# Will this change to a Trainium2 kernel pass its check?

The kernel runs 3 model parts in a row (pythia1b, helium, granmoe) on the 8 cores of one Trainium2 chip. It is written with Tile and Bass and kept as a source tree under src/, which a build step joins into one file. The check builds it, runs it in the instruction-level simulator with the race detector on, and compares the outputs with a reference. The source before the change passes.

## The change

~~~diff
--- a/src/common/exchange.py
+++ b/src/common/exchange.py
@@ -57,6 +57,13 @@
     port = _open(k, name, after)
     inst = k.pool.remote_sem_update_broadcast(port.arrived, port.sent)
     port.total = inst.ins.remote_sem_inc()
+def probe(k, name, *after):
+    from concourse import mybir
+    k.hold(k.pool, *after)
+    by = mybir.InstRemoteDMABroadcastHostgenTriggerAnt.BY_STORE
+    for r in range(1, 8):
+        sem = k.tc.alloc_semaphore(f"probe_{name}_{r}")
+        k.pool.remote_sem_update_broadcast(sem, signals=tuple(((core ^ r, by),) for core in range(NODE_CORES)))
 def scatter(k, name, send, recv, *after):
     _send(k, name, recv, send, after, rearrange="R p S t -> S p R t")
 def lane_of(ap, lane):
--- a/src/pythia1b/second.py
+++ b/src/pythia1b/second.py
@@ -22,6 +22,7 @@
             d = 2 * i + lane
             mlp.down_tiles(k, [d], 1, slice(0, HALF), 4 + i % 4, k.a["send_b"][:, d : d + 1, :])
         exchange.scatter(k, f"part_b{lane}", lane_of(k.a["send_b"], lane), k.a[f"recv_b{lane}"], k.now("act"))
+        exchange.probe(k, f"b{lane}", *([k.loaded["h_up_hi1"]] if lane else []))
 def turn_keys(k):
     transposed = [prepare.transpose_keys(k, group, bank) for group, bank in enumerate(KEY_BANKS)]
     k.hold(k.dve, k.weights_folded)
@@ -54,5 +55,6 @@
         yield from mlp.down_steps(k, tiles, 0, LATE_TOKENS, bank, k.a["send_late"][:, d : tiles.stop, :], step=2)
 def send_late(k, *after):
     exchange.scatter(k, "part_late", both_lanes(k.a["send_late"]), k.a["recv_late"], *after)
+    exchange.probe(k, "pl")
     k.down_done = k.now("pe")
 
--- a/src/schedule.py
+++ b/src/schedule.py
@@ -108,10 +108,13 @@
     exchange.signal(k, "read", k.kept, *k.squared, k.h_in_ready[1, 7])
     h_body.gate_and_up(k)
     exchange.signal(k, "gated", k.gate_up_done)
+    exchange.probe(k, "gu")
     prepare.clear_parts(k)
     second.place_late_first(k)
     h_body.down_first(k)
+    exchange.probe(k, "hd", k.loaded["h_down6"])
     exchange.gather(k, "x", k.a["send_x"], k.a["recv_x"], k.shared, arrival(k, "read"))
+    exchange.probe(k, "x")
 def end_of_layer_two(k):
     k.stream.feed(g_load.values(k))
     take(h_body.down_lane(k, 0))
@@ -125,6 +128,7 @@
     g_body.decode(k, lane_1)
     second.send_late(k, k.late_parts, arrival(k, "gated"))
     exchange.scatter(k, "part_z", k.a["g_part"].rearrange("p (s c) -> p s c", s=CORES), k.a["recv_part"], k.part_z, arrival(k, "x"))
+    exchange.probe(k, "pz")
     exchange.to_root(k, [from_first_columns(k, f"rows_h{n}", k.pieces_h[n]) for n in range(2)])
     g_finish.sum_parts(k)
     g_body.late_rows(k)
~~~

## Review

The diff adds exchange.probe, which allocates seven semaphores per call and broadcasts to them without any visible waiter. This look reads src/common/exchange.py around that hunk. How do _open, signal and scatter allocate their semaphores, order the sends and count the arrivals?

~~~text
$ cat -n src/common/exchange.py | sed -n '1,80p'
1	from typing import NamedTuple
2	from concourse.libnrt import PhysicalAddress
3	from concourse.replica_groups import get_dma_mask_from_physical, logical_to_physical_core_id
4	from src.common.order import Mark
5	from src.common.shapes import CORES, OWN
6	NODE_CORES, ALL_ENGINES = 128, 16
7	class Port:
8	    def __init__(self, k, name):
9	        self.arrived, self.sent = (k.tc.alloc_semaphore(f"{kind}_{name}") for kind in ("arrived", "sent"))
10	        self.total, self.own = 0, k.pool.remote_dma_broadcast_local_sem_inc
11	def _open(k, name, after):
12	    port = k.ports[name] = Port(k, name)
13	    k.hold(k.pool, *after)
14	    return port
15	def _send(k, name, out, in_, after, **pattern):
16	    port = _open(k, name, after)
17	    inst = k.pool.remote_dma_broadcast_einops(out, in_, port.arrived, port.sent, **pattern)
18	    port.total = inst.ins.remote_sem_inc()
19	class Job(NamedTuple):
20	    name: str
21	    transfers: list
22	    after: tuple
23	    from_root: bool = True
24	def to_root(k, jobs):
25	    ports = [Port(k, job.name) for job in jobs]
26	    for port, job in zip(ports, jobs):
27	        senders = range(0 if job.from_root else 1, CORES)
28	        port.total, port.own = sum(_engines(r) for r in senders) * len(job.transfers), ALL_ENGINES * len(job.transfers)
29	        k.ports[job.name] = port
30	    for arm in k.pool.switch_core_id(n=NODE_CORES):
31	        rank = arm.logical % CORES
32	        root = PhysicalAddress.from_phys(logical_to_physical_core_id(arm.logical - rank))
33	        mask = get_dma_mask_from_physical(arm.pa.phys, root.phys)
34	        assert mask.bit_count() == _engines(rank)
35	        for port, job in zip(ports, jobs):
36	            for mark in job.after:
37	                k.pool.wait_ge(mark.sem, mark.value)
38	            sent = 0
39	            if rank or job.from_root:
40	                for to, source in job.transfers:
41	                    k.pool.remote_dma(to(rank), source, port.arrived, port.sent, root.pnc, root.rid, mask)
42	                    sent += _engines(rank)
43	            if rank:
44	                k.pool.sem_inc(port.arrived, port.total)
45	            if sent < port.own:
46	                k.pool.sem_inc(port.sent, port.own - sent)
47	def all_sent(k):
48	    for name in k.ports:
49	        k.hold(k.pool, sent(k, name))
50	def _engines(rank):
51	    return ALL_ENGINES if rank < CORES // 2 else 8
52	def arrival(k, name):
53	    return Mark(k.ports[name].arrived, k.ports[name].total, None)
54	def sent(k, name):
55	    return Mark(k.ports[name].sent, k.ports[name].own, None)
56	def signal(k, name, *after):
57	    port = _open(k, name, after)
58	    inst = k.pool.remote_sem_update_broadcast(port.arrived, port.sent)
59	    port.total = inst.ins.remote_sem_inc()
60	def scatter(k, name, send, recv, *after):
61	    _send(k, name, recv, send, after, rearrange="R p S t -> S p R t")
62	def lane_of(ap, lane):
63	    return ap.rearrange("p (i j) t -> p j i t", j=2)[:, lane]
64	def both_lanes(ap):
65	    return ap.rearrange("p (i j) t -> p i (j t)", j=2)
66	def gather(k, name, mine, every, *after):
67	    _send(k, name, every, mine, after, repeat="R p f -> S p R f")
68	def row_transfer(piece, rows):
69	    return lambda rank: rows[:, rank * OWN : (rank + 1) * OWN], piece
~~~

Lines 7-14 and 56-59 show a Port taking two semaphores, with k.hold on k.pool ahead of the broadcast; probe keeps no Port, and all_sent at 47-49 waits only on k.ports. Hazards so far: a signals argument that the library rejects, semaphore numbers running out, the remote queue filling, and a blocked k.pool. Where is remote_sem_update_broadcast defined, and where is BY_STORE handled?

~~~text
$ grep -rnE 'def remote_sem_update_broadcast|BY_STORE|HostgenTrigger|def remote_sem_inc' lib/concourse
(library or docs, not printed)
~~~

lib/concourse/tile.py line 1256 defines the collective form of the call, line 115 shows a one-peer signals table like that of probe, and lib/concourse/open_sends.py line 162 tests BY_STORE. This look reads tile.py from line 1250. What does the call do with signals?

~~~text
$ cat -n lib/concourse/tile.py | sed -n '1250,1325p'
(library or docs, not printed)
~~~

The grep listed lib/concourse/open_sends.py with its BY_STORE test at lines 160-162. This look reads the file's lines 1-80. Which rule does it enforce on sends that are open, and does it count sends by store?

~~~text
$ cat -n lib/concourse/open_sends.py | sed -n '1,80p'
(library or docs, not printed)
~~~

tile.py line 1287 passes the signals through for the collective form, and open_sends.py guards ring resets against sends counted on a kernel semaphore; its lines 1-80 did not show the rule on BY_STORE, so that stays open. The diff calls probe six times, one of them for each lane. Which k.pool work and waits on semaphores does src/schedule.py hold?

~~~text
$ cat -n src/schedule.py | sed -n '22,101p'
22	        store.rows_landed(k, section, "rows_b")
23	    store.prompt_b(k)
24	    with k.open("second") as section:
25	        forget_first(k)
26	        end_of_layer_two(k)
27	        layer_three(k)
28	        store.rows_landed(k, section, "rows_early")
29	        section.finish("rows_h0", k.pieces_h[0])
30	        section.finish("rows_h1", k.pieces_h[1])
31	        section.finish("g_part recv_part", k.z_summed)
32	        section.finish("recv_z", k.z_summed)
33	        section.finish("g_rows", k.residual_kept)
34	        section.finish("rows_late", k.piece_late)
35	    store.prompt_early(k)
36	    stored(k, "rows_h0", store.helium_0)
37	    stored(k, "rows_h1", store.helium_1)
38	    stored(k, "rows_late", store.prompt_late)
39	    with k.open("final"):
40	        g_finish.rows(k)
41	        exchange.all_sent(k)
42	    store.decoded(k)
43	def finish_first(k, section):
44	    section.finish("hid_b", k.keys_read)
45	    section.finish("h_hid h_root h_tmp0 h_tmp1", k.joined[6])
46	    section.finish("h_down w_o w_down recv_x", k.now("pe"))
47	    for bank in k.banks[:4]:
48	        section.finish(f"bank{bank.number}", *bank.free)
49	    section.finish("x w_v w_q w_k h_a h_m w_up", k.up_done)
50	    section.finish("w_gate h_up_lo h_up_hi h_in0 h_in1 recv_b0 recv_b1", k.gate_up_done)
51	    section.finish("k_past", k.keys_read)
52	    section.finish("hid_a", k.hid_ready[0, 7])
53	    section.finish("mix_t", k.mixed)
54	    section.finish("own_b", k.folded_b)
55	    section.finish("own_early fold_tmp recv_early", k.folded_early)
56	    section.finish("f_q f_k f_v", k.weights_folded)
57	    section.finish("keys_t", k.keys_repeated)
58	    section.finish("recv_y0 recv_y1", k.h_in_ready[1, 7])
59	    section.finish("y_last", k.kept)
60	    section.finish("recv_z", k.parts_cleared)
61	    section.finish("send_late late_first", k.late_placed)
62	    section.finish("g_x g_mix", k.cleared)
63	    section.finish("x_own", k.small["rest"].now())
64	    section.finish("rows_2", k.small["biases"].now())
65	    section.finish("g_wo", k.output_crossed)
66	    section.finish("send_h send_x", k.now("act"))
67	    section.finish_others(k.gate_up_done)
68	def forget_first(k):
69	    k.hid_ready, k.joined = {key: None for key in k.hid_ready}, [None] * 7
70	    k.mixed = k.folded_early = k.keys_repeated = k.cleared = k.kept = k.parts_cleared = None
71	def stored(k, rows, out):
72	    with k.open(rows) as section:
73	        store.rows_landed(k, section, rows)
74	    out(k)
75	def layer_one(k):
76	    for sp_half, act_half in zip(load.prompt(k, 0), load.prompt(k, 1)):
77	        k.stream.load(k.sp, *sp_half)
78	        k.stream.load(k.act, *act_half)
79	    vectors.load_gains(k)
80	    vectors.load_small(k)
81	    k.stream.feed(load.projections(k) + load.up(k) + load.out(k))
82	    vectors.load_own(k)
83	    k.stream.feed(g_load.projections(k) + g_load.keys(k))
84	    prompt.projections(k, prompt.front(k))
85	    k.stream.feed(h_load.gate(k) + h_load.up_low(k), k.k_filled)
86	    prompt.attention_and_up(k)
87	    k.hold(k.pool, k.softmax_done)
88	    project.clear(k)
89	    second.up_first_half(k)
90	    k.stream.feed(h_load.up_high(k), k.up_done)
91	    second.down_second_half(k)
92	    second.turn_keys(k)
93	    k.folded_b = [second.gather_half_b(k, lane) for lane in range(2)][-1]
94	    prepare.repeat_keys(k)
95	    second.down_early(k, range(0, 16, 2))
96	    second.down_late_first(k, (5, 6))
97	    second.turn_half_b(k, second.ROWS_BANK)
98	    halves = [row_transfer(k.a["piece_b"][:, n, :], k.a["rows_b"][:, n]) for n in range(2)]
99	    exchange.to_root(k, [exchange.Job("rows_b", halves, (*k.pieces_b, arrival(k, "y1")))])
100	    second.send_early(k)
101	    k.stream.feed(h_load.down(k) + g_load.output(k), arrival(k, "y1"), sent(k, "y1"), sent(k, "rows_b"))
~~~

Line 41 calls all_sent inside the section "final", and it covers only names in k.ports, so the probe semaphores have no waiter there. Further hazard: a probe increment that lands while the end of the context clears or the ring resets. Where does lib/concourse allocate semaphores and free them?

~~~text
$ grep -rnE 'def alloc_semaphore|def remote_sem_update_broadcast|out of semaphores|free_semaphore|remote_sem_alloc_barrier|undelivered|still in flight|never waited|NUM_SEM|num_semaphores' lib/concourse
(library or docs, not printed)
~~~

The grep of lib earlier listed bass_core_rust.pyi line 332 as the stub of remote_sem_update_broadcast, the form that probe calls on k.pool. Does this stub, with its neighbours, state what an absent local semaphore means, which signals are legal and how many sends may be outstanding?

~~~text
$ cat -n lib/concourse/bass_core_rust.pyi | sed -n '325,392p'
(library or docs, not printed)
~~~

The stub lets local_sem be absent and accepts a signals table, but states no limit; the grep points to lib/concourse/tile_rust.pyi lines 734-751, where a semaphore from alloc_semaphore is freed at the close of the context, or earlier by free_semaphores in a critical section. Open are capacity, ring space, blocking on Tile's own completion semaphores and the final clear. What do the pages in docs state about these for data-less signals and for semaphores that no instruction waits on?

~~~text
$ grep -rnE 'local_sem|hostgen|REBASE|remote_sem_update|alloc_semaphore|semaphores? (that|which|left|are|is)|256 sem|DMAHOSTGEN|by store' docs
(library or docs, not printed)
~~~

The docs lines settled neither the semaphore capacity nor the case of a stored signal that nothing waits for. To settle what follows the last probe: where does src allocate semaphores or start exchanges, and how do sections open and close?

~~~text
$ grep -rnE 'alloc_semaphore|exchange\.(signal|gather|scatter|to_root|all_sent)|tile_critical|TileContext|def hold|def open|sem_clear|barrier|rebase|free_sem|def (load|finish|now|stop|__exit__)' src
src/schedule.py:41:        exchange.all_sent(k)
src/schedule.py:43:def finish_first(k, section):
src/schedule.py:99:    exchange.to_root(k, [exchange.Job("rows_b", halves, (*k.pieces_b, arrival(k, "y1")))])
src/schedule.py:108:    exchange.signal(k, "read", k.kept, *k.squared, k.h_in_ready[1, 7])
src/schedule.py:110:    exchange.signal(k, "gated", k.gate_up_done)
src/schedule.py:114:    exchange.gather(k, "x", k.a["send_x"], k.a["recv_x"], k.shared, arrival(k, "read"))
src/schedule.py:121:    exchange.to_root(k, [early])
src/schedule.py:127:    exchange.scatter(k, "part_z", k.a["g_part"].rearrange("p (s c) -> p s c", s=CORES), k.a["recv_part"], k.part_z, arrival(k, "x"))
src/schedule.py:128:    exchange.to_root(k, [from_first_columns(k, f"rows_h{n}", k.pieces_h[n]) for n in range(2)])
src/schedule.py:132:    exchange.to_root(k, [from_first_columns(k, "rows_late", k.piece_late), z])
src/common/kit.py:20:    def open(self, name, ends=("pe", "act", "dve")):
src/common/kit.py:22:    def hold(self, engine, *marks):
src/common/kit.py:30:    def now(self, engine):
src/common/arena.py:58:def open_arena(nc, plans):
src/common/stream.py:8:    def load(self, queue, name, out, in_, *after, **dma):
src/common/order.py:9:        self.k, self.sem, self.step, self.value = k, k.tc.alloc_semaphore(name), step, 0
src/common/order.py:14:    def now(self):
src/common/order.py:25:    def finish(self, names, *marks):
src/common/order.py:28:    def finish_others(self, mark):
src/common/order.py:31:    def finish_loads(self, names):
src/common/order.py:45:        k.tc.no_sync_barrier()
src/common/order.py:46:        self.critical = k.tc.tile_critical(name=self.name, done=self.done)
src/common/order.py:49:    def __exit__(self, kind, value, trace):
src/common/order.py:56:            k.tc.no_sync_barrier()
src/common/order.py:72:def hold(k, engine, marks):
src/common/vectors.py:15:def load_gains(k):
src/common/vectors.py:19:def load_small(k):
src/common/vectors.py:27:def load_own(k):
src/common/exchange.py:9:        self.arrived, self.sent = (k.tc.alloc_semaphore(f"{kind}_{name}") for kind in ("arrived", "sent"))
src/pythia1b/finish.py:32:def open_late(k, banks):
src/pythia1b/second.py:24:        exchange.scatter(k, f"part_b{lane}", lane_of(k.a["send_b"], lane), k.a[f"recv_b{lane}"], k.now("act"))
src/pythia1b/second.py:34:    exchange.gather(k, f"y{lane}", k.a["own_b"][:, lane, :], k.a[f"recv_y{lane}"], folded, arrival(k, f"part_b{lane}"), k.keys_read)
src/pythia1b/second.py:43:    exchange.scatter(k, "part_early", both_lanes(k.a["send_early"]), k.a["recv_early"], k.now("act"), arrival(k, "y1"))
src/pythia1b/second.py:56:    exchange.scatter(k, "part_late", both_lanes(k.a["send_late"]), k.a["recv_late"], *after)
src/granmoe/prepare.py:38:def load_library(k):
src/build.py:158:def load(name):
src/helium/body.py:48:    exchange.scatter(k, f"part_h{lane}", send, k.a[f"recv_h{lane}"], k.now("act"), k.now("dve"), arrival(k, "gated"))
~~~

src/common/exchange.py line 9 and src/common/order.py line 9 show allocations, and order.py line 46 wraps work in a critical section; after part_z the exchange calls at lines 128 and 132 are to_root. Still open: a probe increment against the closing clear, the capacity, and the untracked completion. Which checks does lib/concourse/bass_interp.py make on capacity and on clears?

~~~text
$ grep -rnE 'local_sem.*(None|without|needs|must)|without (a )?local_sem|[Ss]emaphore.*(race|cleared|clear while|unwaited|reset while)|by store|[Oo]ut of semaphores|No (more )?(free )?semaphores|outstanding.*(hostgen|send|trigger)|(ring|descriptor)s?.*(full|overflow|capacity)|MAX_.*HOSTGEN|RING_(SIZE|DESC)|HOSTGEN.*= [0-9]+' lib/concourse/bass_interp.py
(library or docs, not printed)
~~~

The grep over src gave order.py lines 9 and 46 as the places where counters and critical sections arise. This look reads that file whole. What does hold put on an engine, and can a Mark refer to work traced later than the probe that waits on it?

~~~text
$ cat -n src/common/order.py | sed -n '1,80p'
1	from typing import NamedTuple
2	ENGINES = ("pe", "act", "dve", "pool", "sp")
3	class Mark(NamedTuple):
4	    sem: object
5	    value: int
6	    section: str | None
7	class Count:
8	    def __init__(self, k, name, step=1):
9	        self.k, self.sem, self.step, self.value = k, k.tc.alloc_semaphore(name), step, 0
10	    def mark(self, inst):
11	        inst.then_inc(self.sem, self.step)
12	        self.value += self.step
13	        return self.now()
14	    def now(self):
15	        return Mark(self.sem, self.value, self.k.section.name)
16	class Bank:
17	    def __init__(self, number):
18	        self.number, self.free = number, ()
19	class Past(dict):
20	    def __missing__(self, name):
21	        return None
22	class Section:
23	    def __init__(self, k, name, ends):
24	        self.k, self.name, self.ends, self.finished = k, name, ends, {}
25	    def finish(self, names, *marks):
26	        for name in names.split():
27	            self.finished[name] = marks
28	    def finish_others(self, mark):
29	        rest = [name for name in self.k.a.touched if name not in self.finished and not name.startswith("bank")]
30	        self.finish(" ".join(rest), mark)
31	    def finish_loads(self, names):
32	        for name in names.split():
33	            self.finished[name] = self.k.stream.marks(name)
34	    def __enter__(self):
35	        k = self.k
36	        assert k.section is None
37	        k.section, k.seen = self, {}
38	        for count in k.all_counts():
39	            count.value = 0
40	        for bank in k.banks:
41	            bank.free = ()
42	        k.a.touched.clear()
43	        k.loaded = Past()
44	        self.done = {}
45	        k.tc.no_sync_barrier()
46	        self.critical = k.tc.tile_critical(name=self.name, done=self.done)
47	        self.critical.__enter__()
48	        return self
49	    def __exit__(self, kind, value, trace):
50	        k = self.k
51	        if kind is None:
52	            self.list_done()
53	        k.section = None
54	        stop = self.critical.__exit__(kind, value, trace)
55	        if kind is None:
56	            k.tc.no_sync_barrier()
57	        return stop
58	    def list_done(self):
59	        k = self.k
60	        ends = [k.counts[name].now() for name in self.ends if k.counts[name].value]
61	        lists = {(m.sem, m.value): [] for marks in self.finished.values() for m in marks}
62	        free = {f"bank{b.number}": b.free for b in k.banks}
63	        for name in sorted(k.a.touched):
64	            marks = self.finished.get(name) or free.get(name) or ends
65	            for mark in marks:
66	                assert mark.section == self.name, f"{name}: finished at a mark of section {mark.section}"
67	                lists.setdefault((mark.sem, mark.value), []).append(k.a.whole(name))
68	        for c in k.all_counts():
69	            if c.value:
70	                lists.setdefault((c.sem, c.value), [])
71	        self.done.update(lists)
72	def hold(k, engine, marks):
73	    for mark in marks:
74	        if mark is None:
75	            continue
76	        assert mark.section in (None, k.section.name), f"a mark of section {mark.section} is waited for in {k.section.name}"
77	        key = (id(engine), id(mark.sem))
78	        if k.seen.get(key, 0) < mark.value:
79	            engine.wait_ge(mark.sem, mark.value)
80	            k.seen[key] = mark.value
~~~

Marks in order.py carry the value counted when now() runs, a missing load gives None, and hold only adds waits, so the lines show no wait on later work there; the grep of bass_interp.py named no capacity or clear rule. Open: a ring reset while counted sends wait for all_sent. Does the BY_STORE test in open_sends.py lines 160-162 exclude store signals from ring use, and what counts as a reset?

~~~text
$ cat -n lib/concourse/open_sends.py | sed -n '110,189p'
(library or docs, not printed)
~~~

open_sends.py lines 158-162 answer the first part of the question: a signal stored by Pool's sequencer does not use the descriptor rings, so that check does not count probe. Lines 110-189 did not show all reset rules. Capacity and the closing clear remain open. Does the check report a probe increment that is not ordered with the clear of its semaphore?

## Verdict

1. The change adds probe: seven fresh semaphores per call, each raised on a peer by a stored signal from k.pool. It records no Port and adds no wait on those semaphores.
2. Blocked engine: the holds name loads. order.py lines 14-15 fix a mark's value when it is taken, line 21 gives None for a missing load, and lines 72-80 add plain waits. A cycle looks unlikely, but src/common/stream.py was not read.
3. Ring reset: open_sends.py lines 158-162 exempt stored signals from ring use. Its check is therefore likely unaffected; the code that inserts resets was not read.
4. Semaphore capacity: each probe takes seven and each Port two (exchange.py line 9). No limit was read, so this is open.
5. Data: the signals carry none, so no tile is shared or overwritten.
6. Count: ordinary exchanges have arrived and sent semaphores, and all_sent (exchange.py lines 47-49, called at schedule.py line 41) waits for the sends in k.ports. The probe semaphores are outside k.ports. After part_z and probe pz, the exchanges seen at schedule.py lines 128 and 132 go to the root, so a non-root core likely has nothing that orders a peer's probe increment before its own end. tile_rust.pyi lines 734-751 say that a semaphore from alloc_semaphore is freed at the close of the context, or earlier by free_semaphores in a critical section. Whether a closing barrier covers this was not read.
7. Weighed most: the unordered increment against the closing clear, likely a semaphore race.

Forecast: semaphore race.

## The check

~~~text
tile_stack_pythia1b_helium_granmoe.py: 42 modules, 1737 lines
E   concourse.bass_interp.WorkerRaceCondition: Worker process crashed during simulation: 2 (exit code 1), 3 (exit code 1), 4 (exit code 1), 5 (exit code 1), 6 (exit code 1), 7 (exit code 1), 8 (exit code 1)
E   Worker 2 raised bass_rust.SemaphoreRace: Pool (I-6981) clears semaphore 120:probe_b0_1 from 1 to 0 but is not ordered after these increments of it, which may then land after it:
E     core 0 (I-1267) (incremented it to 1)
E   (The other workers' errors are in this exception's `raised`, and on stderr.)
1 failed
~~~

## Finding the cause

The check answers yes: Pool on worker 2, core 1, clears probe_b0_1, and core 0's increment is not ordered before it. A wait for each arrival is the missing piece. Where does src/common/kit.py, named by the earlier grep, set ports, and may the kit hold a list of marks to be waited for at the end?

~~~text
$ cat -n src/common/kit.py | sed -n '1,60p'
1	from itertools import islice
2	from concourse import mybir
3	from src.common.order import ENGINES, Bank, Count, Section, hold
4	from src.common.stream import Stream
5	ALU = mybir.AluOpType
6	ACT = mybir.ActivationFunctionType
7	class Kit:
8	    def __init__(self, tc, arena, ins, outs):
9	        self.tc, self.nc, self.a, self.ins, self.outs = tc, tc.nc, arena, ins, outs
10	        self.pe, self.act, self.dve = tc.nc.tensor, tc.nc.scalar, tc.nc.vector
11	        self.pool, self.sp = tc.nc.gpsimd, tc.nc.sync
12	        self.counts = {name: Count(self, "count_" + name) for name in ENGINES}
13	        self.banks = [Bank(b) for b in range(8)]
14	        self.section, self.seen = None, {}
15	        self.stream = Stream(self)
16	        self.small = {name: Count(self, "small_" + name, step=16) for name in ("gains", "trig", "biases", "rest")}
17	        self.loaded, self.ports, self.squared = {}, {}, ()
18	    def all_counts(self):
19	        return [*self.counts.values(), *self.stream.slots, *self.small.values()]
20	    def open(self, name, ends=("pe", "act", "dve")):
21	        return Section(self, name, ends)
22	    def hold(self, engine, *marks):
23	        hold(self, engine, marks)
24	    def done(self, engine, inst):
25	        return self.counts[engine].mark(inst)
26	    def settle(self, engine, inst):
27	        mark = self.done(engine, inst)
28	        self.hold(getattr(self, engine), mark)
29	        return mark
30	    def now(self, engine):
31	        return self.counts[engine].now()
32	    def bank(self, number):
33	        self.hold(self.pe, *self.banks[number].free)
34	        self.banks[number].free = ()
35	    def release(self, number, *marks):
36	        self.banks[number].free += marks
37	def take(steps, n=99):
38	    for _ in islice(steps, n):
39	        pass
~~~

Worker 2 is the first reported, and seven workers raised. This look asks which semaphores the other workers name in check.log, whether each one is a probe semaphore with a single increment to 1, and whether any other race or limit is reported alongside.

~~~text
$ grep -rnE 'clears semaphore|incremented it|Race:|Error:' check.log
30:bass_rust.SemaphoreRace: Pool (I-6981) clears semaphore 120:probe_b0_1 from 1 to 0 but is not ordered after these increments of it, which may then land after it:
45:bass_rust.SemaphoreRace: Pool (I-6981) clears semaphore 120:probe_b0_1 from 1 to 0 but is not ordered after these increments of it, which may then land after it:
60:bass_rust.SemaphoreRace: Pool (I-6981) clears semaphore 120:probe_b0_1 from 1 to 0 but is not ordered after these increments of it, which may then land after it:
75:bass_rust.SemaphoreRace: Pool (I-6981) clears semaphore 120:probe_b0_1 from 1 to 0 but is not ordered after these increments of it, which may then land after it:
90:bass_rust.SemaphoreRace: Pool (I-6981) clears semaphore 120:probe_b0_1 from 1 to 0 but is not ordered after these increments of it, which may then land after it:
105:bass_rust.SemaphoreRace: Pool (I-6981) clears semaphore 120:probe_b0_1 from 1 to 0 but is not ordered after these increments of it, which may then land after it:
120:bass_rust.SemaphoreRace: Pool (I-6981) clears semaphore 120:probe_b0_1 from 1 to 0 but is not ordered after these increments of it, which may then land after it:
136:E   Worker 2 raised bass_rust.SemaphoreRace: Pool (I-6981) clears semaphore 120:probe_b0_1 from 1 to 0 but is not ordered after these increments of it, which may then land after it:
137:E     core 0 (I-1267) (incremented it to 1)
~~~

A cure could keep the probe marks beside k.ports and wait for them in all_sent, which is in the exchange.py lines read at 47-49. This look asks where the whole of src reads k.ports, exchange.probe or all_sent, so that an added store of marks disturbs no other reader.

~~~text
$ grep -rnE 'ports|probe|all_sent|__slots__' src
src/schedule.py:41:        exchange.all_sent(k)
src/schedule.py:111:    exchange.probe(k, "gu")
src/schedule.py:115:    exchange.probe(k, "hd", k.loaded["h_down6"])
src/schedule.py:117:    exchange.probe(k, "x")
src/schedule.py:131:    exchange.probe(k, "pz")
src/common/kit.py:17:        self.loaded, self.ports, self.squared = {}, {}, ()
src/common/exchange.py:12:    port = k.ports[name] = Port(k, name)
src/common/exchange.py:25:    ports = [Port(k, job.name) for job in jobs]
src/common/exchange.py:26:    for port, job in zip(ports, jobs):
src/common/exchange.py:29:        k.ports[job.name] = port
src/common/exchange.py:35:        for port, job in zip(ports, jobs):
src/common/exchange.py:47:def all_sent(k):
src/common/exchange.py:48:    for name in k.ports:
src/common/exchange.py:53:    return Mark(k.ports[name].arrived, k.ports[name].total, None)
src/common/exchange.py:55:    return Mark(k.ports[name].sent, k.ports[name].own, None)
src/common/exchange.py:60:def probe(k, name, *after):
src/common/exchange.py:65:        sem = k.tc.alloc_semaphore(f"probe_{name}_{r}")
src/pythia1b/second.py:25:        exchange.probe(k, f"b{lane}", *([k.loaded["h_up_hi1"]] if lane else []))
src/pythia1b/second.py:58:    exchange.probe(k, "pl")
src/build.py:5:modules may use the same name. Not supported: "import *", imports of src modules inside a function, look-ups of a
src/build.py:68:        self.imports = list(dict.fromkeys([m for m, _, _ in self.names.values()] + list(self.modules.values())))
src/build.py:163:        for m in LOADED[name].imports:
src/build.py:184:        for x in (*m.imports, *sorted(m.strong)):
~~~

check.log holds the message on probe_b0_1 seven times and once more in the summary; the one increment line found is that of core 0 for worker 2. The grep over src lists no reader of the probe semaphores, and kit.py line 17 sets ports, so a separate list disturbs no reader. Does waiting for every probe arrival in all_sent order the clears and let the check pass?

The message names Pool (I-6981) clearing probe_b0_1 from 1 to 0; each of the seven listed cores receives that increment from core ^ 1, for example core 0 for worker 2. In src/common/exchange.py the probe lines 60-66 allocate seven semaphores and send one stored signal to each, but keep no Port and no mark. all_sent, lines 47-49, waits for the sends in k.ports, and the grep over src shows no other use of the probe semaphores. The increment has arrived, but no wait makes Pool's clear come after it, so it could also land later. The alloc_semaphore line in probe, which discards each handle after its broadcast, sets this off. No semaphore of any probe has a wait of its own; the detector likely stopped at the first cleared.

~~~diff
--- a/src/common/exchange.py
+++ b/src/common/exchange.py
@@ -47,6 +47,7 @@
 def all_sent(k):
     for name in k.ports:
         k.hold(k.pool, sent(k, name))
+    k.hold(k.pool, *k.probes)
 def _engines(rank):
     return ALL_ENGINES if rank < CORES // 2 else 8
 def arrival(k, name):
@@ -63,6 +64,7 @@
     by = mybir.InstRemoteDMABroadcastHostgenTriggerAnt.BY_STORE
     for r in range(1, 8):
         sem = k.tc.alloc_semaphore(f"probe_{name}_{r}")
+        k.probes.append(Mark(sem, 1, None))
         k.pool.remote_sem_update_broadcast(sem, signals=tuple(((core ^ r, by),) for core in range(NODE_CORES)))
 def scatter(k, name, send, recv, *after):
     _send(k, name, recv, send, after, rearrange="R p S t -> S p R t")
--- a/src/common/kit.py
+++ b/src/common/kit.py
@@ -15,6 +15,7 @@
         self.stream = Stream(self)
         self.small = {name: Count(self, "small_" + name, step=16) for name in ("gains", "trig", "biases", "rest")}
         self.loaded, self.ports, self.squared = {}, {}, ()
+        self.probes = []
     def all_counts(self):
         return [*self.counts.values(), *self.stream.slots, *self.small.values()]
     def open(self, name, ends=("pe", "act", "dve")):
~~~

Pool waits for value 1 on every probe semaphore in the final section, so its later clears are ordered after the peers' increments. The check likely passes. Each semaphore receives one increment, so the waits can be met; a new stop would likely come from the section's rules for waits.

~~~text
tile_stack_pythia1b_helium_granmoe.py: 42 modules, 1740 lines
Relative error of output 0 in the simulator: 4.123e-03
Relative error of output 1 in the simulator: 4.885e-03
Relative error of output 2 in the simulator: 4.939e-03
1 passed
~~~

The fix was run again with one part left out at a time (lines of the changed kernel):
- src/common/exchange.py:50: needed; without it: E   concourse.bass_interp.WorkerRaceCondition: Worker process crashed during simulation: 2 (exit code 1), 5 (exit code 1), 7 (exit code 1)
- src/common/exchange.py:66: needed; without it: E   concourse.bass_interp.WorkerRaceCondition: Worker process crashed during simulation: 2 (exit code 1), 3 (exit code 1), 4 (exit code 1), 5 (exit code 1), 6 (exit code 1), 7 (exit code 1), 8 (exit c
- src/common/kit.py:18: needed; without it: E   AttributeError: 'common_kit__Kit' object has no attribute 'probes'

## Why

In src/common/exchange.py, probe allocated seven semaphores per call and had a peer raise each one, but nothing in src/ waited for them: all_sent waited for the sent semaphores of k.ports, and probe recorded no port. The changed kernel failed with SemaphoreRace: on worker 2, Pool (I-6981) cleared probe_b0_1 from 1 to 0 without being ordered after core 0's increment (I-1267). With a wait on Pool for value 1 on every probe semaphore in all_sent, the check passed; with that line, 50, left out, workers crashed again. The printed messages name no other probe semaphore, and the runs do not isolate which of the waits are needed.

In these runs, the version whose probe semaphores were raised by peers with no wait for them failed, while the version that waited for each of them passed, as did the source before, which had none.

Read before the verdict: src/common/exchange.py:1-80, lib/concourse/tile.py:1250-1325, lib/concourse/open_sends.py:1-80, src/schedule.py:22-101, lib/concourse/bass_core_rust.pyi:325-392, src/common/order.py:1-80, lib/concourse/open_sends.py:110-189.
